# Will this change to a Trainium2 kernel pass its check?

The kernel runs 4 model parts in a row (aimv2, gmlpb, mamba370, rnnt) on the 8 cores of one Trainium2 chip. It is written with Tile and Bass and kept as a source tree under src/, which a build step joins into one file. The check builds it, runs it in the instruction-level simulator with the race detector on, and compares the outputs with a reference. The source before the change passes.

## The change

~~~diff
--- a/src/aimv2/plan.py
+++ b/src/aimv2/plan.py
@@ -11,19 +11,19 @@
         "x_rs": Buf([128, 2], F32, "start", "a_norm", 4),
         "hT": Buf([128, DK, T], BF16, "a_norm", "a_att"),
         "w_qkv": Buf([128, 3, DK, E], BF16, "start", "a_att"),
-        "qT": Buf([128, T], BF16, "a_qkv", "a_mlp2"),
-        "kT": Buf([128, T], BF16, "a_qkv", "a_mlp2"),
-        "v": Buf([128, TILES, E], BF16, "a_qkv", "a_mlp2"),
-        "att_p": Buf([128, T], BF16, "a_att", "a_mlp2", 2),
-        "att_pt": Buf([128, TILES, 128], BF16, "a_att", "a_mlp2", 2),
-        "att_s": Buf([128, 4], F32, "a_att", "a_mlp2", 4),
-        "att_o": Buf([128, E], BF16, "a_att", "a_mlp2", 2),
+        "qT": Buf([128, T], BF16, "a_qkv", "a_mlp3"),
+        "kT": Buf([128, T], BF16, "a_qkv", "a_mlp3"),
+        "v": Buf([128, TILES, E], BF16, "a_qkv", "a_mlp3"),
+        "att_p": Buf([128, T], BF16, "a_att", "a_mlp3", 2),
+        "att_pt": Buf([128, TILES, 128], BF16, "a_att", "a_mlp3", 2),
+        "att_s": Buf([128, 4], F32, "a_att", "a_mlp3", 4),
+        "att_o": Buf([128, E], BF16, "a_att", "a_mlp3", 2),
         "w_o": Buf([128, HEADS, 1024], BF16, "a_norm", "a_down"),
-        "w_dn0": Buf([128, HT, 512], BF16, "a_norm", "a_mlp2"),
+        "w_dn0": Buf([128, HT, 512], BF16, "a_norm", "a_mlp3"),
         "w_dn1": Buf([128, HT, 512], BF16, "a_mlp", "g_spat"),
         "hid_ab": Buf([128, HT, 2, 96], BF16, "a_mlp", "g_spat"),
-        "act_ab": Buf([128, 2, 96], F32, "a_mlp", "a_mlp2", 3),
-        "w_guC": Buf([128, 2, DK, 352], BF16, "a_mlp2", "r_mlp"),
+        "act_ab": Buf([128, 2, 96], F32, "a_mlp", "a_mlp3", 3),
+        "w_guC": Buf([128, 2, DK, 352], BF16, "a_down", "r_mlp"),
         "w_dnC": Buf([128, 3, 1024], BF16, "m_in", "end"),
         "h2_c_all": Buf([128, 8, DK, 64], BF16, "start", "r_mlp"),
         "rs_diag": Buf([64, 2, 64], BF16, "a_down", "g_in"),
@@ -33,8 +33,8 @@
         "sums_c": Buf([128, 8, DK, 64], BF16, "start", "end"),
     }
     for i, (_, n) in enumerate(LOADS):
-        b[f"w_gu{i}"] = Buf([128, 2, DK, 128 * n], BF16, "a_norm", "a_mlp" if i == 0 else "a_mlp2")
-    for part, att, o, up, end in (("ab", "a_att", "a_oproj", "a_mlp2", "m_in"), ("c", "a_att", "a_mlp2", "m_in", "end")):
+        b[f"w_gu{i}"] = Buf([128, 2, DK, 128 * n], BF16, "a_norm", ("a_mlp", "a_mlp2", "a_mlp3")[i])
+    for part, att, o, up, end in (("ab", "a_att", "a_oproj", "a_mlp3", "m_in"), ("c", "a_att", "a_mlp3", "m_in", "end")):
         n = PARTS[part][0]
         b |= {
             f"x_own_{part}": Buf([n, 1024], BF16, "a_norm", "a_att"),
@@ -50,9 +50,9 @@
         }
         for half in range(2):
             if part == "ab":
-                born, dies = ("a_mlp2", "g_in") if half == 0 else ("a_down", "g_out")
+                born, dies = ("a_mlp3", "g_in") if half == 0 else ("a_down", "g_out")
                 b |= {f"part_own{half}": Buf([128, 4, 96], F32, born, dies), f"part_peer{half}": Buf([128, 4, 96], F32, born, dies)}
                 b[f"part_got{half}"] = Buf([128, 4, 96], F32, "start", dies)
             b[f"y0_{part}{half}"] = Buf([n, 512], BF16, "g_in" if part == "ab" else "r_in", "end")
-    return b | vectors.bufs("aimv2", 8, "start", "a_att", "a_mlp2")
+    return b | vectors.bufs("aimv2", 8, "start", "a_att", "g_in")
 
--- a/src/gmlpb/plan.py
+++ b/src/gmlpb/plan.py
@@ -7,7 +7,7 @@
         "long_row": Buf([128, HALF], BF16, "start", "r_in"),
         "short_row": Buf([128, T], BF16, "start", "g_out"),
         "g_w_in1": Buf([128, DK, HALF], BF16, "a_mlp", "g_in"),
-        "g_w_in0": Buf([128, DK, HALF], BF16, "a_down", "g_spat"),
+        "g_w_in0": Buf([128, DK, HALF], BF16, "a_mlp3", "g_spat"),
         "g_wpT": Buf([128, TILES, T], BF16, "a_oproj", "g_spat"),
         "g_gain": Buf([N, 2, HALF], BF16, "a_oproj", "g_in"),
         "g_w_out": Buf([P, CT, D], BF16, "a_down", "g_out"),
--- a/src/gmlpb/spatial.py
+++ b/src/gmlpb/spatial.py
@@ -16,6 +16,6 @@
         add_row(env, ps[:].rearrange("p c n -> p (c n)"), prm.short, cut, 0, start=True, stop=False)
         for i in range(TILES):
             nc.tensor.matmul(ps[:], side[:, i, P * h : P * h + P], prm.turned[:, i, cut], start=False, stop=i == TILES - 1)
-        nc.scalar.copy(out=mixed[:, :, h, at : at + n], in_=ps[:])
-    return mixed
+        sent = nc.scalar.copy(out=mixed[:, :, h, at : at + n], in_=ps[:])
+    return mixed, sent
 
--- a/src/gmlpb/stages.py
+++ b/src/gmlpb/stages.py
@@ -40,11 +40,13 @@
         env.background("rest", "swap")
     def spatial(self):
         env = self.env
-        mixed = spatial(env, self.prm, self.side)
+        mixed, sent = spatial(env, self.prm, self.side)
         env.exchange.broadcast(self.got[:].rearrange("p (r h) n -> p r h n", r=CORES), mixed[:], rearrange="R p S h n -> S p R h n")
+        env.stream.hold(sent)
         gate_half(env, self.prm, self.h, self.u, CT // 2, CT, (0, 1, 2))
         env.background("rest", "sum")
         env.background("c", "up2")
+        warm(env, 4, 7)
     def finish(self):
         self.env.y1 = out_proj(self.env, self.prm, self.u, self.got)
     def emit(self):
--- a/src/mamba370/plan.py
+++ b/src/mamba370/plan.py
@@ -4,7 +4,7 @@
 def bufs():
     sp = {f"m_sp{i}": Buf([128, TILES, MYH], F32, "m_in", "m_in") for i in range(2)}
     return sp | vectors.bufs("mamba", 32, "a_norm", "g_spat", "r_rec") | {
-        "m_raw": Buf([128, 2, DK, WIDTH], BF16, "a_down", "m_in"),
+        "m_raw": Buf([128, 2, DK, WIDTH], BF16, "g_out", "m_in"),
         "m_raw_dt": Buf([128, 2, DK, MYH], BF16, "a_norm", "m_in"),
         "m_low_dt": Buf([128, MYH], F32, "g_in", "m_in", 2),
         "m_low": Buf([128, WIDTH], F32, "g_in", "m_in", 2),
--- a/src/schedule.py
+++ b/src/schedule.py
@@ -17,7 +17,7 @@
 from src.rnnt import plan as rnnt_plan
 from src.rnnt.stages import Rnnt
 E = mybir.EngineType
-STAGES = "start a_norm a_qkv a_att a_oproj a_mlp a_mlp2 a_down g_in g_spat g_out m_in m_mix m_out r_in r_rec r_mlp end".split()
+STAGES = "start a_norm a_qkv a_att a_oproj a_mlp a_mlp2 a_mlp3 a_down g_in g_spat g_out m_in m_mix m_out r_in r_rec r_mlp end".split()
 REMOTE = "got_ab got_c h2_ab part_got0 part_got1 g_side_all g_got h2_c_all m_h_all m_x_rows m_got sums_c".split()
 def run(tc, ins, outs):
     bufs = consts.BUFS | aimv2_plan.bufs() | gmlpb_plan.bufs() | mamba_plan.bufs() | rnnt_plan.bufs()
@@ -38,20 +38,19 @@
                 keep()
             gmlpb.prm.vec.turn(6)
             gmlpb.prm.gains((4, 5, 7))
-            gmlpb.prm.load_in(1)
-            aimv2.tp.load_up()
+            for half in (1, 0):
+                gmlpb.prm.load_in(half)
             bg.add("rest", aimv2.rest())
             aimv2.feed_forward()
-            gmlpb.prm.load_in(0)
-            mamba.prm.load()
+            gmlpb.prm.load_out()
+            aimv2.tp.load_up()
             gmlpb.norm()
             gmlpb.project(aimv2.first_rows)
-            gmlpb.prm.load_out()
-            bg.add("m", mamba.prm.prepare())
-            bg("m", "fold3")
             gmlpb.spatial()
+            mamba.prm.load()
             gmlpb.finish()
             bg("c", "up4")
+            bg.add("m", mamba.prm.prepare())
             mamba.enter()
             aimv2.tp.load_down()
             rnnt.prm.fetch("w_in")
~~~

## Review

The diff adds a stage a_mlp3, moves lifetimes of many buffers, moves loads in src/schedule.py, and adds a hold and a warm in spatial. Which order of stages and calls does src/schedule.py set before the change?

~~~text
$ cat -n src/schedule.py | sed -n '1,80p'
1	from itertools import chain, zip_longest
2	from concourse import mybir
3	from src.aimv2 import plan as aimv2_plan
4	from src.aimv2.emit import boxes
5	from src.aimv2.stages import Aimv2
6	from src.common import consts, vectors
7	from src.common.background import Background, warm
8	from src.common.env import Env
9	from src.common.exchange import Exchange
10	from src.common.pipeline import Pipeline
11	from src.common.sends import Outbox
12	from src.common.stream import Stream
13	from src.gmlpb import plan as gmlpb_plan
14	from src.gmlpb.stages import Gmlpb
15	from src.mamba370 import plan as mamba_plan
16	from src.mamba370.stages import Mamba
17	from src.rnnt import plan as rnnt_plan
18	from src.rnnt.stages import Rnnt
19	E = mybir.EngineType
20	STAGES = "start a_norm a_qkv a_att a_oproj a_mlp a_mlp2 a_down g_in g_spat g_out m_in m_mix m_out r_in r_rec r_mlp end".split()
21	REMOTE = "got_ab got_c h2_ab part_got0 part_got1 g_side_all g_got h2_c_all m_h_all m_x_rows m_got sums_c".split()
22	def run(tc, ins, outs):
23	    bufs = consts.BUFS | aimv2_plan.bufs() | gmlpb_plan.bufs() | mamba_plan.bufs() | rnnt_plan.bufs()
24	    with Env(tc, ins, outs, STAGES, bufs) as env:
25	        env.stream, env.background, env.pipeline = Stream(env), Background(), Pipeline(env)
26	        env.y0_boxes, env.outbox = boxes(env), {i: Outbox(env, f"y{i}", outs[i][:, :]) for i in (1, 2, 3)}
27	        bg = env.background
28	        env.exchange = Exchange(env, REMOTE, [o.box for o in (*env.y0_boxes.values(), *env.outbox.values())], 20)
29	        with env.exchange.open(), tc.manual_schedule(engines={E.PE, E.Activation, E.DVE, E.SP, E.Pool}):
30	            vectors.clear_rows(env, ("aimv2", "gmlpb", "mamba", "rnnt", "long_row", "short_row", "tiny_row"))
31	            env.consts = consts.Consts(env)
32	            aimv2, gmlpb, mamba, rnnt = Aimv2(env), Gmlpb(env), Mamba(env), Rnnt(env)
33	            aimv2.attend(gmlpb.prm.load_early, lambda: [layer.prm.load_small() for layer in (gmlpb, mamba, rnnt)])
34	            warm(env, 6, 2)
35	            aimv2.cross()
36	            stores = list(gmlpb.prm.turn_pos(range(4), (4, 5, 6, 7)))
37	            for keep in stores + list(gmlpb.prm.turn_pos((4, 5), (4, 5))):
38	                keep()
39	            gmlpb.prm.vec.turn(6)
40	            gmlpb.prm.gains((4, 5, 7))
41	            gmlpb.prm.load_in(1)
42	            aimv2.tp.load_up()
43	            bg.add("rest", aimv2.rest())
44	            aimv2.feed_forward()
45	            gmlpb.prm.load_in(0)
46	            mamba.prm.load()
47	            gmlpb.norm()
48	            gmlpb.project(aimv2.first_rows)
49	            gmlpb.prm.load_out()
50	            bg.add("m", mamba.prm.prepare())
51	            bg("m", "fold3")
52	            gmlpb.spatial()
53	            gmlpb.finish()
54	            bg("c", "up4")
55	            mamba.enter()
56	            aimv2.tp.load_down()
57	            rnnt.prm.fetch("w_in")
58	            bg("c", "silu1")
59	            gmlpb.emit()
60	            bg.finish("rest")
61	            bg.finish("m")
62	            bg.add("w_o", mamba.prm.prepare_out())
63	            mamba.scan()
64	            rnnt.prm.fetch("w_back")
65	            bg("c", "silu2")
66	            bg.finish("w_o")
67	            bg("c", "down1")
68	            mamba.finish()
69	            rnnt.prm.fetch("w_o")
70	            stores = chain(*(box.thirds() for box in (env.y0_boxes["ab", 0], env.y0_boxes["ab", 1], env.outbox[1])))
71	            for _ in zip_longest(rnnt.prm.fetch_slowly("w_mup", "w_mdown"), stores):
72	                pass
73	            bg.add("y2", mamba.rest())
74	            rnnt.recur()
75	            env.outbox[2].store([lambda t: t[:, :]])
76	            rnnt.finish()
~~~

Which files does src/ hold, so that the allocator and the stream code can be found?

~~~text
$ wc -l src/*
    1 src/NAME
   89 src/aimv2/attention.py
   10 src/aimv2/config.py
   20 src/aimv2/emit.py
   67 src/aimv2/mlp.py
   47 src/aimv2/mlp_tp.py
   76 src/aimv2/norm_in.py
   58 src/aimv2/oproj.py
   57 src/aimv2/plan.py
   50 src/aimv2/qkv.py
   76 src/aimv2/stages.py
  206 src/build.py
   56 src/common/arena.py
   25 src/common/background.py
   32 src/common/consts.py
   22 src/common/env.py
   44 src/common/exchange.py
   28 src/common/norms.py
   22 src/common/pipeline.py
    7 src/common/rows.py
   35 src/common/sends.py
   14 src/common/shards.py
   32 src/common/stream.py
    7 src/common/tables.py
   15 src/common/tokens.py
   26 src/common/vectors.py
    5 src/gmlpb/config.py
   13 src/gmlpb/out.py
   38 src/gmlpb/params.py
   29 src/gmlpb/plan.py
   34 src/gmlpb/project.py
   20 src/gmlpb/spatial.py
   52 src/gmlpb/stages.py
    6 src/main.py
   10 src/mamba370/config.py
    9 src/mamba370/conv.py
   28 src/mamba370/decay.py
   66 src/mamba370/mix.py
   15 src/mamba370/norm_in.py
   30 src/mamba370/out.py
   70 src/mamba370/params.py
   43 src/mamba370/plan.py
   35 src/mamba370/project.py
   23 src/mamba370/spread.py
   55 src/mamba370/stages.py
    4 src/rnnt/config.py
   19 src/rnnt/drive.py
   58 src/rnnt/mlp.py
   33 src/rnnt/params.py
   25 src/rnnt/plan.py
   37 src/rnnt/recur.py
   12 src/rnnt/stages.py
   76 src/schedule.py
 1967 total
~~~

The first listing gave the order of the stages and calls; the second gave the file list with src/common/arena.py and src/common/stream.py. How does the arena place buffers by stage?

~~~text
$ cat -n src/common/arena.py | sed -n '1,56p'
1	from dataclasses import dataclass
2	from math import prod
3	from concourse import mybir
4	BF16, F32 = mybir.dt.bfloat16, mybir.dt.float32
5	LIMIT, BANK = 208 * 1024, 2048
6	@dataclass
7	class Buf:
8	    shape: list
9	    dtype: object
10	    born: str
11	    dies: str
12	    slots: int = 1
13	    @property
14	    def bytes(self):
15	        size = prod(self.shape[1:]) * (2 if self.dtype == BF16 else 4)
16	        return (size + 31) // 32 * 32 * self.slots
17	def first_fit(bufs, stages, key):
18	    at, done = {}, []
19	    for name, b in sorted(bufs.items(), key=key):
20	        lo, hi = stages.index(b.born), stages.index(b.dies)
21	        assert lo <= hi, name
22	        off = 0
23	        for o, size, l, h in sorted(done):
24	            if l <= hi and lo <= h and o < off + b.bytes and off < o + size:
25	                off = o + size
26	        at[name] = off
27	        done.append((off, b.bytes, lo, hi))
28	    return max(o + s for o, s, _, _ in done), at
29	def place(bufs, stages):
30	    span = lambda b: stages.index(b.dies) - stages.index(b.born) + 1
31	    keys = [lambda kv: (-kv[1].bytes, kv[0]), lambda kv: (-kv[1].bytes * span(kv[1]), kv[0]), lambda kv: (-span(kv[1]), -kv[1].bytes, kv[0])]
32	    keys += [lambda kv: (kv[1].bytes < 4096, -span(kv[1]), -kv[1].bytes, kv[0]), lambda kv: (kv[1].bytes < 8192, stages.index(kv[1].born), -kv[1].bytes, kv[0])]
33	    keys += [lambda kv, e=e: (-kv[1].bytes * span(kv[1]) ** e, kv[0]) for e in (0.25, 0.5, 0.75, 1.5, 2.0)]
34	    keys += [lambda kv, b=b: (kv[1].bytes < b, stages.index(kv[1].born), -kv[1].bytes, kv[0]) for b in (2048, 4096, 11000, 16000)]
35	    keys += [lambda kv, b=b: (kv[1].bytes < b, stages.index(kv[1].dies), -kv[1].bytes, kv[0]) for b in (2048, 4096, 8192, 11000, 16000)]
36	    top, at = min((first_fit(bufs, stages, k) for k in keys), key=lambda r: r[0])
37	    assert top <= LIMIT, f"SBUF plan needs {top} of {LIMIT} bytes"
38	    return at
39	class Arena:
40	    def __init__(self, env, stages, bufs):
41	        self.bufs, self.at, self.count = bufs, place(bufs, stages), {}
42	        self.sbuf, self.psum = env.pool("arena"), env.psum_pool("banks")
43	    def tile(self, name, shape=None):
44	        b, n = self.bufs[name], self.count.get(name, 0)
45	        self.count[name] = n + 1
46	        off = self.at[name] + b.bytes // b.slots * (n % b.slots)
47	        return self.sbuf.tile(list(shape or b.shape), b.dtype, offset=off, name=f"{name}_{n}")
48	    def bank(self, i, shape, dtype=F32):
49	        n = self.count[i] = self.count.get(i, 0) + 1
50	        return self.psum.tile(list(shape), dtype, offset=BANK * i, name=f"bank{i}_{n}")
51	class Banks:
52	    def __init__(self, arena, banks):
53	        self.arena, self.banks, self.n = arena, list(banks), 0
54	    def tile(self, shape, dtype=F32):
55	        self.n += 1
56	        return self.arena.bank(self.banks[(self.n - 1) % len(self.banks)], shape, dtype)
~~~

src/common/arena.py lines 17 to 38 reuse bytes when stage intervals do not meet, take the lowest top of several orders, and assert against 208*1024; the tiles go to one pool with explicit offsets. What does Stream.hold do, and which queue does it order?

~~~text
$ cat -n src/common/stream.py | sed -n '1,32p'
1	from concourse import mybir
2	SYNC = mybir.DependencyInfo(mybir.DependencyClass.Sync, mybir.DependencyReason.DATA)
3	RING, PIECE = 4, 256 * 1024
4	class Stream:
5	    def __init__(self, env):
6	        self.env, self.held, self.n = env, None, 0
7	        self.ring = [env.tc.alloc_semaphore(f"stream{i}") for i in range(RING)]
8	    def load(self, dst, src):
9	        self.release(self.env.nc.sync.dma_start(out=dst, in_=src).ins)
10	    def aside(self, dst, src):
11	        self.env.nc.gpsimd.dma_start(out=dst, in_=src)
12	    def weights(self, tile, *moves):
13	        tc, sync, pieces, done = self.env.tc, self.env.nc.sync, [], {}
14	        for dst, src in moves:
15	            k, step = dst.shape[1], max(1, PIECE // (2 * dst.shape[0] * dst.shape[2]))
16	            pieces += [(dst[:, i : min(k, i + step), :], src[:, i : min(k, i + step), :]) for i in range(0, k, step)]
17	        with tc.tile_critical(name=f"load{self.n}", done=done):
18	            self.release(tc.active_crit_inst)
19	            for p, (dst, src) in enumerate(pieces):
20	                sem, lap = self.ring[(self.n + p) % RING], p // RING
21	                if lap:
22	                    sync.wait_ge(sem, 16 * lap)
23	                sync.dma_start(out=dst, in_=src).then_inc(sem, 16)
24	            for r in range(min(RING, len(pieces))):
25	                done[self.ring[(self.n + r) % RING], 16 * ((len(pieces) - r - 1) // RING + 1)] = [tile]
26	        self.n += len(pieces)
27	    def release(self, ins):
28	        if self.held is not None:
29	            self.env.tc.add_manual_dep(ins, self.held.ins.name, SYNC, reason="queue policy")
30	            self.held = None
31	    def hold(self, after):
32	        self.held = after
~~~

Stream.hold stores one instruction that the next load or weights call on the sync queue depends on. The tensor-parallel MLP of aimv2 holds load_up and load_down, which src/schedule.py calls. Which tiles do they load?

~~~text
$ cat -n src/aimv2/mlp_tp.py | sed -n '1,47p'
1	from concourse import bass
2	from src.aimv2.config import DK, TP, TP_TILES
3	from src.aimv2.mlp import silu_times
4	from src.common.env import ALU
5	from src.common.tokens import C, CORES
6	class MlpTp:
7	    def __init__(self, env):
8	        self.env = env
9	    def load_up(self):
10	        env, ins, cols = self.env, self.env.ins, bass.ds(self.env.pid * TP, TP)
11	        self.w = env.tile("w_guC")
12	        env.stream.weights(self.w, *((self.w[:, j], ins[f"aimv2_w_{key}"][:, cols].rearrange("(k p) h -> p k h", p=128)) for j, key in enumerate(("gate", "up"))))
13	    def load_down(self):
14	        env, self.w_dn = self.env, self.env.tile("w_dnC")
15	        for m, (h0, n) in enumerate(TP_TILES):
16	            env.stream.load(self.w_dn[:n, m, :], env.ins["aimv2_w_down"][bass.ds(env.pid * TP + h0, n), :])
17	    def run(self, x2, h2):
18	        env, nc = self.env, self.env.nc
19	        all_h2, sums = (env.exchange.tiles[n] for n in ("h2_c_all", "sums_c"))
20	        env.exchange.broadcast(all_h2[:], h2[:], repeat="R p k n -> S p R k n")
21	        yield "h2_sent"
22	        hid = env.tile("hid_c")
23	        for m, (h0, n) in enumerate(TP_TILES):
24	            ps = [env.bank(b, [128, CORES, C]) for b in ((4, 5) if m else (6, 7))]
25	            for j in range(2):
26	                for k in range(DK):
27	                    nc.tensor.matmul(ps[j][:n], self.w[:, j, k, h0 : h0 + n], all_h2[:, :, k, :], start=k == 0, stop=k == DK - 1)
28	                    if k % 4 == 3:
29	                        yield f"up{4 * m + 2 * j + k // 4 + 1}"
30	            silu_times(env, hid[:n, m, :], env.tile("act_c")[:n], *(p[:n].rearrange("p r c -> p (r c)") for p in ps))
31	            yield f"silu{m}"
32	        banks, part = env.banks([4, 5]), env.tile("part_c")
33	        for d in range(DK):
34	            ps = banks.tile([128, CORES, C])
35	            for m, (_, n) in enumerate(TP_TILES):
36	                nc.tensor.matmul(ps[:], self.w_dn[:n, m, 128 * d : 128 * d + 128], hid[:n, m, :], start=m == 0, stop=m == 2)
37	            nc.scalar.copy(out=part[:, :, d, :], in_=ps[:])
38	            yield f"down{d + 1}"
39	        self.y0T = env.tile("y0T_c")
40	        env.exchange.broadcast(sums[:], part[:], rearrange="R p S d n -> S p R d n")
41	        yield "part_sent"
42	        ps = env.bank(4, [128, DK, C])
43	        for r in range(CORES):
44	            nc.tensor.matmul(ps[:], env.consts.ident[:], sums[:, r], start=r == 0, stop=r == CORES - 1)
45	            yield f"sum{r + 1}"
46	        nc.vector.tensor_tensor(out=self.y0T[:], in0=ps[:], in1=x2[:], op=ALU.add)
47	        yield "y0"
~~~

Lines 24 to 31 of src/aimv2/mlp_tp.py create the c accumulators in banks 6 and 7 before up1 and write the bank 7 one only after up2, while the new warm(env, 4, 7) follows up2. The hazards are the bank 7 order, the Stream.hold order, and the moved loads and their bytes. What does warm allocate, and where does background stop?

~~~text
$ cat -n src/common/background.py | sed -n '1,25p'
1	class Background:
2	    def __init__(self):
3	        self.chains, self.passed = {}, {}
4	    def add(self, name, gen):
5	        self.chains.setdefault(name, []).append(gen)
6	        self.passed.setdefault(name, [])
7	    def step(self, name):
8	        chain = self.chains.get(name, [])
9	        while chain:
10	            try:
11	                self.passed[name].append(next(chain[0]))
12	                return self.passed[name][-1]
13	            except StopIteration:
14	                chain.pop(0)
15	    def __call__(self, name, last):
16	        assert last not in self.passed[name], f"{name}: {last} is behind {self.passed[name][-1]}"
17	        while (at := self.step(name)) != last:
18	            assert at is not None, f"{name} has no step {last}: {self.passed[name]}"
19	    def finish(self, name):
20	        while self.step(name) is not None:
21	            pass
22	def warm(env, n, bank=7):
23	    ps = env.bank(bank, [128, 512])
24	    for i in range(n):
25	        env.nc.tensor.matmul(ps[:], env.consts.ident[:], env.consts.tri[:], start=i == 0, stop=i == n - 1)
~~~

The bank 7 order needs the rules of the tile library. Where do the documents state when a tile at a given offset is released and what a later tile over it waits for?

~~~text
$ grep -rnE 'offset=|[Oo]verlap|auto.?release|releas(e|ed) (when|at|on|after)|[Dd]eadlock' docs
(library or docs, not printed)
~~~

The mamba load and prepare calls move behind the spatial stage. What do they load and fold?

~~~text
$ cat -n src/mamba370/params.py | sed -n '1,70p'
1	from concourse import bass
2	from src.common.env import ACT, ALU
3	from src.common.rows import broadcast
4	from src.common.tables import LOG_EXP, use
5	from src.common.vectors import Vectors
6	from src.mamba370.config import COLS, DK, E, INNER, MYH, TAPS, VAL, W_O, WIDTH
7	class Params:
8	    def __init__(self, env):
9	        self.env, self.ins, self.w_o = env, env.ins, []
10	    def load_small(self):
11	        env, load, ins, pid = self.env, self.env.stream.aside, self.ins, self.env.nc.gpsimd.partition_id()
12	        taps = ins["mamba370_taps"]
13	        parts = [("g_o", ins["mamba370_g_o"], 128)]
14	        parts += [(f"val{j}", taps[j, bass.ds(pid * VAL, VAL)], 128) for j in range(TAPS)]
15	        parts += [(f"pg{j}", taps[j, INNER : INNER + 256], 128) for j in range(TAPS)]
16	        self.vec, self.tiny = Vectors(env, "mamba", parts), env.rows["tiny_row"]
17	        self.vec.load(load)
18	        self.gain16, self.raw_dt = env.tile("m_g_a16"), env.tile("m_raw_dt")
19	        for half in range(2):
20	            rows = slice(512 * half, 512 * half + 512)
21	            load(self.raw_dt[:, half], ins["mamba370_w_dt"][rows, :].rearrange("(p k) c -> p k c", k=DK))
22	            load(self.gain16[:, half, :], ins["mamba370_g_a"][rows].rearrange("(p k) -> p k", k=DK))
23	        for j, key in enumerate(("dt_bias", "a_log", "skip")):
24	            load(self.tiny[:1, MYH * j : MYH * j + MYH], ins[f"mamba370_{key}"][:].unsqueeze(0))
25	    def load(self):
26	        env, ins, w_u = self.env, self.ins, self.ins["mamba370_w_u"]
27	        self.raw = env.tile("m_raw")
28	        srcs = [("val", w_u[:, bass.ds(env.pid * VAL, VAL)]), ("pg", w_u[:, INNER : INNER + 256]), ("gate", ins["mamba370_w_z"][:, :])]
29	        moves = [(COLS[key], half, src[512 * half : 512 * half + 512, :].rearrange("(p k) c -> p k c", k=DK)) for key, src in srcs for half in range(2)]
30	        env.stream.weights(self.raw, *((self.raw[:, half, :, c : c + n], src) for (c, n), half, src in moves))
31	    def load_out(self, part):
32	        w, src, k0 = self.env.tile(f"m_w_o{part}"), self.ins["mamba370_w_o"].rearrange("(k p) d -> p k d", p=128), len(self.w_o)
33	        self.env.stream.weights(w, (w[:], src[:, k0 : k0 + W_O[part], :]))
34	        self.w_o += [w[:, k, :] for k in range(W_O[part])]
35	    def prepare(self):
36	        env, nc, vec = self.env, self.env.nc, self.vec
37	        self.w, self.diag, self.skip, self.heads = (env.tile(f"m_{n}") for n in ("w", "diag", "skip", "heads"))
38	        vec.turn(3)
39	        gain = env.tile("m_g_a")
40	        nc.vector.tensor_copy(out=gain[:], in_=self.gain16[:])
41	        yield "gain"
42	        for k in range(DK):
43	            low = env.tile("m_low")
44	            nc.scalar.activation(out=low[:], in_=self.raw[:, 0, k, :], func=ACT.Copy, scale=gain[:, 0, k : k + 1])
45	            nc.vector.scalar_tensor_tensor(out=self.w[:, k, :WIDTH], in0=self.raw[:, 1, k, :], scalar=gain[:, 1, k : k + 1], in1=low[:], op0=ALU.mult, op1=ALU.add)
46	            low = env.tile("m_low_dt")
47	            nc.vector.tensor_scalar(out=low[:], in0=self.raw_dt[:, 0, k, :], scalar1=gain[:, 0, k : k + 1], scalar2=None, op0=ALU.mult)
48	            nc.vector.scalar_tensor_tensor(out=self.w[:, k, WIDTH:], in0=self.raw_dt[:, 1, k, :], scalar=gain[:, 1, k : k + 1], in1=low[:], op0=ALU.mult, op1=ALU.add)
49	            yield f"fold{k}"
50	        for c in range(4):
51	            for j in range(TAPS):
52	                col = vec.col(f"val{j}", c) if c < 2 else vec.col(f"pg{j}", c - 2)
53	                nc.vector.tensor_scalar(out=self.diag[:, c, j, :], in0=env.consts.ident[:], scalar1=col, scalar2=None, op0=ALU.mult)
54	            yield f"taps{c}"
55	        self.small()
56	        yield "small"
57	    def small(self):
58	        env, nc, heads = self.env, self.env.nc, self.heads
59	        broadcast(env, heads[:].rearrange("p j h -> p (j h)"), self.tiny, slice(0, 3 * MYH), 0, 3)
60	        use(env, LOG_EXP)
61	        nc.scalar.activation(out=heads[:, 1, :], in_=heads[:, 1, :], func=ACT.Exp)
62	        nc.vector.tensor_scalar(out=heads[:, 1, :], in0=heads[:, 1, :], scalar1=-1.0, scalar2=None, op0=ALU.mult)
63	        for h in range(MYH):
64	            lo = E * (h % 2)
65	            nc.vector.tensor_scalar(out=self.skip[lo : lo + E, h // 2, :], in0=env.consts.ident[lo : lo + E, :], scalar1=heads[lo : lo + E, 2, h : h + 1], scalar2=None, op0=ALU.mult)
66	    def prepare_out(self):
67	        for k in range(sum(W_O)):
68	            self.env.nc.vector.tensor_scalar(out=self.w_o[k], in0=self.w_o[k], scalar1=self.vec.col("g_o", k), scalar2=None, op0=ALU.mult)
69	            if k % 2:
70	                yield f"tiles{k}"
~~~

Background runs c through up2, with both accumulator tiles made and the bank 7 one not yet written; the grep pointed to docs/trainium-docs/programming-models/02-tile.md, lines 48 to 65. Does order count from the making of a tile or from its first write?

~~~text
$ cat -n docs/trainium-docs/programming-models/02-tile.md | sed -n '44,105p'
(library or docs, not printed)
~~~

A tile waits for tiles written earlier on its bytes in program order, so the bank 7 tile of the warm comes before the c accumulator of that bank, which is first written after it. The gmlpb buffers take part in the arena's placement. Which stages and sizes do they have?

~~~text
$ cat -n src/gmlpb/plan.py | sed -n '1,29p'
1	from src.common import vectors
2	from src.common.arena import BF16, F32, Buf
3	from src.gmlpb.config import CT, D, DK, HALF, MY, N, P, T, TILES
4	def bufs():
5	    return vectors.bufs("gmlpb", 24, "a_norm", "g_in", "g_spat") | {
6	        "g_wp": Buf([128, TILES, T], BF16, "a_norm", "a_oproj"),
7	        "long_row": Buf([128, HALF], BF16, "start", "r_in"),
8	        "short_row": Buf([128, T], BF16, "start", "g_out"),
9	        "g_w_in1": Buf([128, DK, HALF], BF16, "a_mlp", "g_in"),
10	        "g_w_in0": Buf([128, DK, HALF], BF16, "a_down", "g_spat"),
11	        "g_wpT": Buf([128, TILES, T], BF16, "a_oproj", "g_spat"),
12	        "g_gain": Buf([N, 2, HALF], BF16, "a_oproj", "g_in"),
13	        "g_w_out": Buf([P, CT, D], BF16, "a_down", "g_out"),
14	        "g_ln_c": Buf([128, DK, N], BF16, "g_in", "g_in"),
15	        "g_ln_sq": Buf([128, DK, N], BF16, "g_in", "g_in"),
16	        "g_ln_rs": Buf([128, N], F32, "g_in", "g_in"),
17	        "g_h": Buf([128, DK, N], BF16, "g_in", "g_spat"),
18	        "g_side": Buf([N, HALF], BF16, "g_in", "g_in"),
19	        "g_st": Buf([N, 3, 6], F32, "g_in", "g_in"),
20	        "g_mv": Buf([N, 2], F32, "g_in", "g_in"),
21	        "g_rs": Buf([N, 1], F32, "g_in", "g_in"),
22	        "g_nrm": Buf([N, HALF], BF16, "g_in", "g_spat"),
23	        "g_side_all": Buf([128, TILES, MY], BF16, "start", "g_spat"),
24	        "g_u": Buf([P, CT, N], BF16, "g_in", "g_out"),
25	        "g_mixed": Buf([P, 8, 2, N], BF16, "g_spat", "g_out"),
26	        "g_got": Buf([P, CT, N], BF16, "start", "g_out"),
27	        "g_prod": Buf([P, CT, N], BF16, "g_out", "g_out"),
28	        "y1": Buf([N, D], BF16, "g_out", "end"),
29	    }
~~~

mamba.prm.prepare turns its vectors in bg.finish(m) now, after g_out. The plan gives the mamba vectors the stages a_norm, g_spat and r_rec: which tile dies at g_spat?

~~~text
$ cat -n src/common/vectors.py | sed -n '1,26p'
1	from src.common.arena import BF16, F32, Buf
2	def bufs(name, n, born, turned, dies):
3	    return {f"{name}_rows": Buf([128, 128], BF16, "start", turned), f"{name}_cols": Buf([128, n], F32, born, dies)}
4	def clear_rows(env, names):
5	    env.rows = {n: env.tile(n if n.endswith("_row") else f"{n}_rows") for n in names}
6	    for t in env.rows.values():
7	        env.nc.vector.memset(t[:], 0.0)
8	class Vectors:
9	    def __init__(self, env, name, parts):
10	        self.env, self.parts, self.base, self.n = env, parts, {}, 0
11	        for key, ap, chunk in parts:
12	            self.base[key] = self.n
13	            self.n += ap.shape[0] // chunk
14	        self.rows, self.cols = env.rows[name], env.tile(f"{name}_cols")
15	        assert self.cols.shape[1] == self.n, (name, self.n)
16	    def load(self, load):
17	        for key, ap, chunk in self.parts:
18	            k = ap.shape[0] // chunk
19	            load(self.rows[self.base[key] : self.base[key] + k, :chunk], ap.rearrange("(r c) -> r c", c=chunk))
20	    def turn(self, bank):
21	        ps = self.env.bank(bank, [128, 128], BF16)
22	        self.env.nc.tensor.transpose(out=ps[:], in_=self.rows[:], identity=self.env.consts.ident[:])
23	        self.env.nc.vector.tensor_copy(out=self.cols[:], in_=ps[:, : self.n])
24	    def col(self, key, i=0, rows=128):
25	        c = self.base[key] + i
26	        return self.cols[:rows, c : c + 1]
~~~

mamba_rows dies at g_spat by the plan and is read by the transpose in bg.finish(m), so tiles of g_out or m_in may wait for it. The tiles g_prod and y1 are born at g_out and are written before the transpose of mamba_rows. Which engines write and read them in out_proj?

~~~text
$ cat -n src/gmlpb/out.py | sed -n '1,13p'
1	from src.common.env import ALU
2	from src.common.rows import add_row
3	from src.gmlpb.config import CT, D, N
4	def out_proj(env, prm, u, got):
5	    nc, y1, prod, ps = env.nc, env.tile("y1"), env.tile("g_prod"), env.bank(0, [N, D])
6	    add_row(env, ps[:], prm.short, slice(0, D), 1, start=True, stop=False)
7	    for c in range(0, CT, 8):
8	        ins = nc.vector.tensor_tensor(out=prod[:, c : c + 8, :], in0=got[:, c : c + 8, :], in1=u[:, c : c + 8, :], op=ALU.mult)
9	    env.stream.hold(ins)
10	    for c in range(CT):
11	        nc.tensor.matmul(ps[:], prod[:, c, :], prm.w_out[:, c, :], start=False, stop=c == CT - 1)
12	    nc.vector.tensor_tensor(out=y1[:], in0=ps[:], in1=env.y0_rows[:], op=ALU.add)
13	    return y1
~~~

The out_proj lines show PE matmuls needing g_prod before the mamba_rows transpose. The offsets from the arena orders and the end of remote sends are still open. Does the changed kernel pass the check?

## Verdict

1. The change moves g_w_in0 ahead of feed_forward, w_guC behind it, m_raw behind spatial, and prepare to bg.finish(m); it adds one hold and one warm.
2. Bytes: 02-tile.md line 48 makes a first write wait for the last use of tiles written earlier on its bytes. g_w_in0, born at a_mlp3, may cover w_gu0 and w_gu1. Attention tiles and act_ab die at a_mlp3, so they cannot share bytes with it.
3. w_guC is loaded before up1 and up2; m_raw before fold0; g_w_out before out_proj.
4. Bank 7: warm writes after up2, before the first write of the c accumulator of that bank, whose matmuls follow up2. By the same rule the accumulator waits for the warm, so no cycle.
5. hold: the m_raw load waits for the scalar copy of spatial.
6. Open, and the weightiest: mamba_rows dies at g_spat but vec.turn reads it after out_proj. If g_prod lay on its 256 bytes, PE would wait on itself: deadlock. A large load there would likely only stall. The offsets were not computed; an overlap with that small tile seems less likely than not.
7. Open too: the SBUF top and remote send ends. Passing is likely.

Forecast: passes.

## The check

~~~text
tile_stack_aimv2_gmlpb_mamba370_rnnt.py: 51 modules, 1814 lines
Relative error of output 0 in the simulator: 3.546e-03
Relative error of output 1 in the simulator: 5.654e-03
Relative error of output 2 in the simulator: 7.380e-03
Relative error of output 3 in the simulator: 8.682e-03
1 passed
~~~

## What the pass rests on

The check passed, so neither open overlap stopped the kernel; those lines do not show where mamba_rows lies. The order chosen here is that the new warm on bank 7 stands at up2, before the first matmul into the c accumulator of that bank. Does a halt at up3, with that accumulator half written, stop the kernel?

The new warm in src/gmlpb/stages.py takes a tile in bank 7. At up2 the up accumulator of mlp_tp.py in bank 7 is made but unwritten, so it comes after the warm and waits for it. At up3 it holds four of its eight products, and its last matmuls and silu_times come later in the program. The warm then has to wait for their last use, while those matmuls stand behind the warm on the PE. The kernel should fail in the build with a cycle of waits.

~~~diff
--- a/src/gmlpb/stages.py
+++ b/src/gmlpb/stages.py
@@ -45,7 +45,7 @@
         env.stream.hold(sent)
         gate_half(env, self.prm, self.h, self.u, CT // 2, CT, (0, 1, 2))
         env.background("rest", "sum")
-        env.background("c", "up2")
+        env.background("c", "up3")
         warm(env, 4, 7)
     def finish(self):
         self.env.y1 = out_proj(self.env, self.prm, self.u, self.got)
~~~

The scheduler of Tile should find the deadlock at the build: the first matmul of the warm waits for the bank 7 accumulator, whose remaining matmuls stand behind the warm on the PE. The simulator should not run.

~~~text
tile_stack_aimv2_gmlpb_mamba370_rnnt.py: 51 modules, 1814 lines
E   concourse.bass_interp.DeadlockException: Deadlock detected!
E   Tile bank7_21_2547 (needed by I-2548, InstMatmult from src/common/background.py:25) is waiting for a slot of tag 'offset=14336 bytes=2048 bufs=1 align_bytes=32' of pool 'banks' (bufs=1); all of that tag's slots are held by bank7_20_2534.
E   Tile m_w_o0_0_2610 (needed by I-6352, InstRemoteWaitInc from src/common/stream.py:17) is waiting for a slot of tag 'offset=16384 bytes=16384 bufs=1 align_bytes=32' of pool 'arena' (bufs=1); live tiles on the bytes of that tag's free slots: g_prod_0_2568.
E   If the tiles on a line above must be live at the same time, raise bufs= for their tag or give some of them another tag.
E   If tiles on the same bytes must be live at the same time, give one of them other bytes, for example with offset= or a larger ring window.
Core 0 deadlocked waiting for tile slot bank7_21_2547 (space=PSUM, bytes=262144, tag=Some("offset=14336 bytes=2048 bufs=1 align_bytes=32_banks_98")) in I-2548
Core 0 deadlocked waiting for tile slot m_w_o0_0_2610 (space=SB, bytes=2097152, tag=Some("offset=16384 bytes=16384 bufs=1 align_bytes=32_arena_95")) in I-6352
(cores stuck: [0]; every core's waits and its program are in check.log)
1 failed
~~~

## Why

The changed kernel passed. One order it rests on is in src/gmlpb/stages.py: warm(env, 4, 7) follows background("c", "up2"). There the bank 7 accumulator of src/aimv2/mlp_tp.py is made but unwritten, since its matmuls begin after up2. With the halt at up3, half of them came before the warm, and Tile's scheduler stopped the build: bank7_21, needed by the matmul at src/common/background.py:25, waited for the slot held by bank7_20. That bears out the bank 7 order alone. The runs do not isolate the moved loads, the new hold or the lifetimes, nor show where mamba_rows lies. To carry away: placing the bank 7 warm among that accumulator's matmuls failed, while keeping bank 7 free of other tiles' writes between those matmuls held.

Read before the verdict: src/schedule.py:1-80, src/common/arena.py:1-56, src/common/stream.py:1-32, src/aimv2/mlp_tp.py:1-47, src/common/background.py:1-25, src/mamba370/params.py:1-70, docs/trainium-docs/programming-models/02-tile.md:44-105, src/gmlpb/plan.py:1-29, src/common/vectors.py:1-26, src/gmlpb/out.py:1-13.
